# Will this change to a Trainium2 kernel pass its check?

The kernel runs 3 model parts in a row (vith, stable3, phimoe) on the 8 cores of one Trainium2 chip. It is written with Tile and Bass and kept as a source tree under src/, which a build step joins into one file. The check builds it, runs it in the instruction-level simulator with the race detector on, and compares the outputs with a reference. The source before the change passes.

## The change

~~~diff
--- a/src/common/rank0.py
+++ b/src/common/rank0.py
@@ -9,11 +9,11 @@
 class Rank0:
     def __init__(self, env):
         self.env, self.waiting = env, []
-    def publish(self, out, mine, first, tiles):
+    def publish(self, out, mine, first, tiles, col=0):
         env, (rows, width) = self.env, mine.shape
         env.arena.count += 1
         whole = env.nc.dram_tensor(f"rows_{env.arena.count}", [CORES * rows, width], BF16)
-        to = out[128 * first:128 * (first + tiles), :].rearrange("(i r b) d -> r i b d", r=CORES, b=16)
+        to = out[128 * first:128 * (first + tiles), col:col + width].rearrange("(i r b) d -> r i b d", r=CORES, b=16)
         with env.tc.collective(replica_groups=GROUPS, shared_outs=[whole[:, :]], sems=1, stream=f"rank0.{env.arena.count}") as cc:
             for arm in env.tc.SwitchCoreId([POOL], n=ARMS):
                 rank = arm.logical % CORES
--- a/src/phimoe/config.py
+++ b/src/phimoe/config.py
@@ -1,5 +1,9 @@
 TOKENS, DIM, KT = 256, 2048, 16
-EXPERTS, FF, FT, FW = 2, 448, 4, 112
+EXPERTS, FF = 2, 448
+CHUNK, CHUNKS = 64, TOKENS // 64
 EPS = 1e-6
 OWN = 32
+FT = 7
+HALVES = 2
+HALF = DIM // HALVES
 
--- a/src/phimoe/down.py
+++ /dev/null
@@ -1,17 +0,0 @@
-from src.common import mm
-from src.common.exchange import Exchange
-from src.phimoe import config as c
-def open_exchange(env):
-    env.got_moe = env.place("phimoe.got")
-    env.moves["y2"] = Exchange(env, env.got_moe)
-def run(env):
-    part = env.place("phimoe.part")
-    for i in range(2):
-        for n in range(4):
-            cols = slice(n * 512, (n + 1) * 512)
-            ps = env.bank(4 + n, [128, 512], name="down3")
-            mm.group(env, ps[:], [(env.hidT3[:, e * c.FT + f, i * 128:(i + 1) * 128], env.w_down3[e][:, f, cols])
-                                  for e in range(c.EXPERTS) for f in range(c.FT)])
-            mm.copy(env, "act" if n % 2 else "dve", part[:, i, cols], ps[:])
-    env.moves["y2"].scatter(part, "R (S b) i d -> S (R b) i d", b=16)
-
--- /dev/null
+++ b/src/phimoe/expert.py
@@ -0,0 +1,38 @@
+from concourse import mybir
+from src.common import mm, norm, turn
+from src.phimoe import config as c
+ACT = mybir.ActivationFunctionType
+def gather(env, sel, banks):
+    hT = env.place("phimoe.hT")
+    for first in range(0, c.KT, 4):
+        ps = env.bank(banks[first // 4 % len(banks)], [128, 4, 2 * c.CHUNK], name="hT3")
+        for n in range(4):
+            mm.group(env, ps[:, n, :], [(turn.features(env.h_all[:, i, :], c.KT, first + n), sel[:, i, :]) for i in range(2)])
+        for n in range(4):
+            k = first + n
+            norm.gain_bias(env, "act" if n % 2 else "dve", hT[:, k, :], ps[:, n, :], env.consts.column("phimoe_g_m", k), env.consts.column("phimoe_b_m", k))
+    return hT
+def hidden(env, e, hT, bank):
+    nc, w = env.nc, env.w_in[e][:].rearrange("p k (j m) -> p k m j", m=c.FT)
+    ps = env.bank(bank, [128, c.FT, c.CHUNK], name="up3")
+    for m in range(c.FT):
+        mm.group(env, ps[:, m, :], [(w[:, k, m, :], hT[:, k, e * c.CHUNK:(e + 1) * c.CHUNK]) for k in range(c.KT)])
+    silu, hid = env.place("phimoe.silu", e), env.place("phimoe.hid", e)
+    for odd in range(2):
+        rows, n = slice(64 * odd, 64 * odd + 64), 4 - odd
+        nc.scalar.activation(silu[rows, 0:n, :], ps[0:64, odd::2, :], ACT.Silu)
+        nc.vector.tensor_mul(hid[rows, 0:n, :], silu[rows, 0:n, :], ps[64:128, odd::2, :])
+    return hid
+def down(env, hids, n, y, bank, engine):
+    cols = slice(n * 512, (n + 1) * 512)
+    ps = env.bank(bank, [2 * c.CHUNK, 512], name="down3")
+    for q in range(4):
+        rows = slice(0, 128 if q < 3 else 64)
+        for e, hid in enumerate(hids):
+            env.nc.tensor.matmul(ps[e * c.CHUNK:(e + 1) * c.CHUNK, :], hid[rows, q, :], env.w_down3[e][rows, q, cols], start=q == 0, stop=q == 3)
+    mm.copy(env, engine, y[:, cols], ps[:])
+def scatter(env, back, y, n, i, bank):
+    ps = env.bank(bank, [128, 512], name="back3")
+    env.nc.tensor.matmul(ps[:], back[:, i, :], y[:, n * 512:(n + 1) * 512], start=True, stop=True)
+    return ps
+
--- a/src/phimoe/hand.py
+++ b/src/phimoe/hand.py
@@ -1,25 +1,14 @@
-from src.common import mm, norm, turn
-from src.common.env import BF16, F32
+from src.common import norm
+from src.common.env import BF16
 from src.common.exchange import Exchange
 from src.phimoe import config as c
 def open_exchange(env):
-    env.hT3_all = env.place("phimoe.hT_all")
-    env.moves["hT3"] = Exchange(env, env.hT3_all)
+    env.h_all = env.place("phimoe.h_all")
+    env.moves["h"] = Exchange(env, env.h_all)
 def run(env):
-    nc, x2 = env.nc, env.y1[0][:, 0:c.DIM]
+    x2 = env.y1[0][:, 0:c.DIM]
     mean, rstd = norm.stats_of(env, [norm.pieces(x2, c.DIM, 512)], c.EPS)
-    hn, hT = env.place("phimoe.hn"), env.place("phimoe.hT")
+    hn = env.place("phimoe.hn")
     norm.normalize(env, hn[:], x2, mean, rstd)
-    pt = env.bank(0, [128, c.KT, c.OWN], BF16, "hT3")
-    for k in range(c.KT):
-        turn.block(env, pt[:, k, :], turn.features(hn, c.KT, k))
-    for k in range(c.KT):
-        norm.gain_bias(env, "act" if k % 2 else "dve", hT[:, k, :], pt[:, k, :], env.consts.column("phimoe_g_m", k), env.consts.column("phimoe_b_m", k))
-    env.moves["hT3"].gather(hT, "R p k j -> S p R k j")
-    env.gate_rows = env.place("phimoe.gate_rows")
-    for e in range(c.EXPERTS):
-        ps = env.bank(1 + e, [128, c.TOKENS], F32, "gate_row")
-        for i in range(2):
-            nc.tensor.matmul(ps[:, i * 128:(i + 1) * 128], env.gates[:, i, e:e + 1].to_broadcast([128, 128]), env.consts.ident[:], start=True, stop=True)
-        mm.copy(env, "act", env.gate_rows[:, e, :], ps[:])
+    env.moves["h"].gather(hn, "R (i b) d -> S (R b) i d", b=16)
 
--- /dev/null
+++ b/src/phimoe/layer.py
@@ -0,0 +1,37 @@
+from src.common import mm
+from src.common.exchange import Exchange
+from src.phimoe import config as c
+from src.phimoe import expert, route, spill
+def prepare(env):
+    route.slots(env, 7)
+    env.sel, env.back = route.select(env, 0, 6, 0)
+def open_exchanges(env):
+    env.got_moe = [env.place("phimoe.got", half) for half in range(c.HALVES)]
+    for half in range(c.HALVES):
+        env.moves["y2", half] = Exchange(env, env.got_moe[half])
+def run(env, filler):
+    over = env.nc.values_load(env.flag[0:1, 0:1], min_val=0, max_val=1)
+    hT = expert.gather(env, env.sel, (0, 1, 2, 3))
+    hids = [expert.hidden(env, e, hT, 4 + e) for e in range(c.EXPERTS)]
+    spill.run(env, over)
+    filler()
+    y = env.place("phimoe.y")
+    for half in range(c.HALVES):
+        part = env.place("phimoe.part", half)
+        for n in (2 * half, 2 * half + 1):
+            expert.down(env, hids, n, y, n % 2, "act")
+            for i in range(2):
+                ps = expert.scatter(env, env.back, y, n, i, 2 + (2 * n + i) % 4)
+                mm.copy(env, "act" if i else "dve", part[:, i, (n % 2) * 512:(n % 2) * 512 + 512], ps[:])
+        spill.add(env, over, part, half)
+        env.moves["y2", half].scatter(part, "R (S b) i d -> S (R b) i d", b=16)
+def reduce(env, half):
+    y2 = env.place("phimoe.y2", half)
+    for n in range(2):
+        ps, at = env.bank(2 * half + n, [c.OWN, 512], name="y2"), half * c.HALF + n * 512
+        env.nc.tensor.matmul(ps[:], env.consts.ident[0:c.OWN, 0:c.OWN], env.y1[0][:, at:at + 512], start=True, stop=False)
+        for i in range(2):
+            env.nc.tensor.matmul(ps[:], env.consts.window(i, c.OWN), env.got_moe[half][:, i, n * 512:(n + 1) * 512], start=False, stop=i == 1)
+        mm.copy(env, "act" if n else "dve", y2[:, n * 512:(n + 1) * 512], ps[:])
+    return y2
+
--- a/src/phimoe/load.py
+++ b/src/phimoe/load.py
@@ -2,19 +2,14 @@
 from src.phimoe import config as c
 from src.vith.load import rows_of
 PACKET = 2048
-def _experts(env, name):
-    ws = [env.place("phimoe." + name, e) for e in range(c.EXPERTS)]
-    return ws, [Load(w, (w[:], rows_of(env.ins["phimoe_" + name][e, :, :])), packet=PACKET) for e, w in enumerate(ws)]
-def gate(env):
-    env.w_gate, loads = _experts(env, "w_gate")
-    return loads
-def up(env):
-    env.w_up3, loads = _experts(env, "w_up")
-    return loads
+def up(env, e):
+    w = env.w_in[e] = env.place(f"phimoe.w_in.{e}")
+    return [Load(w, *((w[:, :, n * c.FF:(n + 1) * c.FF], rows_of(env.ins["phimoe_" + name][e, :, :])) for n, name in enumerate(("w_gate", "w_up"))))]
 def down(env):
     env.w_down3 = [env.place("phimoe.w_down", e) for e in range(c.EXPERTS)]
-    rows = [env.ins["phimoe_w_down"][e, :, :].rearrange("(k p) d -> k p d", p=c.FW) for e in range(c.EXPERTS)]
-    return [Load(w, *((w[:, f, :], rows[e][f, :, :]) for f in range(c.FT)), packet=PACKET) for e, w in enumerate(env.w_down3)]
+    rows = [env.ins["phimoe_w_down"][e, :, :].rearrange("(j m) d -> m j d", m=c.FT) for e in range(c.EXPERTS)]
+    return [Load(w, *((w[64 * (m % 2):64 * (m % 2) + 64, m // 2, :], rows[e][m, :, :]) for m in range(c.FT)), packet=PACKET)
+            for e, w in enumerate(env.w_down3)]
 def gates(env):
     g = env.gates = env.place("phimoe.gates")
     return [Load(g, (g[:], env.ins["phimoe_gates"][:, :].rearrange("(i p) e -> p i e", p=128)))]
--- a/src/phimoe/plan.py
+++ b/src/phimoe/plan.py
@@ -1,20 +1,30 @@
+from concourse import mybir
 from src.common.arena import Buf
 from src.common.env import BF16, F32, P
 from src.phimoe import config as c
+SLOTS = c.EXPERTS * c.CHUNK
 BUFFERS = (
-    Buf("phimoe.w_gate", (P, c.KT, c.FF), BF16, "vith.up.z", "phimoe.up", c.EXPERTS),
-    Buf("phimoe.w_up", (P, c.KT, c.FF), BF16, "stable3.qkv", "phimoe.up", c.EXPERTS),
-    Buf("phimoe.w_down", (c.FW, c.FT, c.DIM), BF16, "stable3.attn", "phimoe.down", c.EXPERTS),
-    Buf("phimoe.gates", (P, 2, c.EXPERTS), BF16, "start", "phimoe.up"),
-    Buf("phimoe.gate_rows", (P, c.EXPERTS, c.TOKENS), BF16, "phimoe.hand", "phimoe.up"),
+    Buf("phimoe.w_in.0", (P, c.KT, 2 * c.FF), BF16, "vith.up.z", "phimoe.up"),
+    Buf("phimoe.w_in.1", (P, c.KT, 2 * c.FF), BF16, "stable3.qkv", "phimoe.up"),
+    Buf("phimoe.w_down", (P, 4, c.DIM), BF16, "stable3.attn", "phimoe.down", c.EXPERTS),
+    Buf("phimoe.gates", (P, 2, c.EXPERTS), BF16, "start", "phimoe.down"),
+    Buf("phimoe.route", (P, 6, 2, c.EXPERTS), F32, "vith.up.z", "phimoe.down"),
+    Buf("phimoe.upper", (P, P), BF16, "start", "vith.down.z"),
+    Buf("phimoe.all_ones", (P, P), BF16, "start", "vith.down.z"),
+    Buf("phimoe.iota", (P, c.CHUNK), F32, "start", "phimoe.down"),
+    Buf("phimoe.sel", (P, 2, SLOTS), BF16, "vith.up.z", "phimoe.down", 2),
+    Buf("phimoe.spread", (P, 2, SLOTS), BF16, "vith.up.z", "phimoe.down"),
+    Buf("phimoe.back", (SLOTS, 2, P), BF16, "vith.up.z", "phimoe.down", 2),
+    Buf("phimoe.flag", (1, 1), mybir.dt.int32, "vith.up.z", "phimoe.down"),
     Buf("phimoe.hn", (c.OWN, c.DIM), BF16, "phimoe.hand", "phimoe.hand"),
-    Buf("phimoe.hT", (P, c.KT, c.OWN), BF16, "phimoe.hand", "phimoe.hand"),
-    Buf("phimoe.hT_all", (P, 8, c.KT, c.OWN), BF16, "stable3.first", "phimoe.up"),
-    Buf("phimoe.silu", (c.FW, c.TOKENS), F32, "phimoe.up", "phimoe.up", 2),
-    Buf("phimoe.hid", (c.FW, c.TOKENS), F32, "phimoe.up", "phimoe.up", 2),
-    Buf("phimoe.hidT", (c.FW, c.EXPERTS * c.FT, c.TOKENS), BF16, "phimoe.up", "phimoe.down"),
-    Buf("phimoe.part", (P, 2, c.DIM), BF16, "phimoe.down", "phimoe.reduce"),
-    Buf("phimoe.got", (P, 2, c.DIM), BF16, "phimoe.hand", "phimoe.reduce"),
-    Buf("phimoe.y2", (c.OWN, c.DIM), BF16, "phimoe.reduce", "phimoe.reduce"),
+    Buf("phimoe.h_all", (P, 2, c.DIM), BF16, "stable3.first", "phimoe.down"),
+    Buf("phimoe.hT", (P, c.KT, SLOTS), BF16, "phimoe.up", "phimoe.down"),
+    Buf("phimoe.silu", (P, 4, c.CHUNK), F32, "phimoe.up", "phimoe.down", c.EXPERTS),
+    Buf("phimoe.hid", (P, 4, c.CHUNK), BF16, "phimoe.up", "phimoe.down", c.EXPERTS),
+    Buf("phimoe.y", (SLOTS, c.DIM), BF16, "phimoe.down", "phimoe.down"),
+    Buf("phimoe.extra", (P, 2, c.DIM), BF16, "phimoe.up", "phimoe.down"),
+    Buf("phimoe.part", (P, 2, c.HALF), BF16, "phimoe.down", "phimoe.reduce", c.HALVES),
+    Buf("phimoe.got", (P, 2, c.HALF), BF16, "phimoe.hand", "phimoe.reduce", c.HALVES),
+    Buf("phimoe.y2", (c.OWN, c.HALF), BF16, "phimoe.reduce", "phimoe.reduce", c.HALVES),
 )
 
--- a/src/phimoe/reduce.py
+++ /dev/null
@@ -1,12 +0,0 @@
-from src.common import mm
-from src.phimoe import config as c
-def run(env):
-    y2 = env.place("phimoe.y2")
-    for n in range(4):
-        cols, ps = slice(n * 512, (n + 1) * 512), env.bank(n, [c.OWN, 512], name="y2")
-        env.nc.tensor.matmul(ps[:], env.consts.ident[0:c.OWN, 0:c.OWN], env.y1[0][:, cols], start=True, stop=False)
-        for i in range(2):
-            env.nc.tensor.matmul(ps[:], env.consts.window(i, c.OWN), env.got_moe[:, i, cols], start=False, stop=i == 1)
-        mm.copy(env, "act" if n % 2 else "dve", y2[:, cols], ps[:])
-    return y2
-
--- /dev/null
+++ b/src/phimoe/route.py
@@ -0,0 +1,44 @@
+from concourse import mybir
+from src.common import mm, turn
+from src.common.env import BF16, F32
+from src.phimoe import config as c
+OP = mybir.AluOpType
+AX = mybir.AxisListType
+GATE, MASK, POS, SLOT, TOTAL = range(5)
+def constants(env):
+    nc = env.nc
+    env.upper, env.all_ones, env.iota = env.place("phimoe.upper"), env.place("phimoe.all_ones"), env.place("phimoe.iota")
+    nc.gpsimd.memset(env.all_ones[:], 1.0)
+    nc.gpsimd.affine_select(out=env.upper[:], in_=env.all_ones[:], compare_op=OP.is_ge, fill=0.0, base=0, pattern=[[1, 128]], channel_multiplier=-1)
+    nc.gpsimd.iota(env.iota[:], pattern=[[1, c.CHUNK]], base=0, channel_multiplier=0, allow_small_or_imprecise_dtypes=True)
+def slots(env, bank):
+    nc, r = env.nc, env.place("phimoe.route")
+    env.route = r
+    mask = env.small.tile([128, 2, c.EXPERTS], BF16, name="gate_mask")
+    nc.vector.tensor_copy(r[:, GATE], env.gates[:])
+    nc.vector.tensor_scalar(r[:, MASK], r[:, GATE], 0.0, None, OP.not_equal)
+    nc.vector.tensor_copy(mask[:], r[:, MASK])
+    ps = env.bank(bank, [128, 3, c.EXPERTS], F32, "route")
+    for i in range(2):
+        mm.group(env, ps[:, i, :], [(env.upper[:], mask[:, i, :])] + [(env.all_ones[:], mask[:, x, :]) for x in range(i)])
+    mm.group(env, ps[:, 2, :], [(env.all_ones[:], mask[:, i, :]) for i in range(2)])
+    nc.vector.tensor_scalar_add(r[:, SLOT], ps[:, 0:2, :], -1.0)
+    most = env.small.tile([128, 1], F32, name="most")
+    nc.vector.tensor_reduce(most[:], ps[:, 2, :], axis=AX.X, op=OP.max)
+    env.flag = env.place("phimoe.flag")
+    nc.vector.tensor_scalar(env.flag[:], most[0:1, :], float(c.CHUNK), None, OP.is_gt)
+def select(env, chunk, bank, copy):
+    nc, r = env.nc, env.route
+    at = env.small.tile([128, 2, c.EXPERTS], F32, name="chunk_slot")
+    nc.vector.tensor_scalar_add(at[:], r[:, SLOT], float(-c.CHUNK * chunk))
+    sel, spread, back = env.place("phimoe.sel", copy), env.place("phimoe.spread"), env.place("phimoe.back", copy)
+    pt = env.bank(bank, [2 * c.CHUNK, 2, 128], BF16, "back")
+    for i in range(2):
+        for e in range(c.EXPERTS):
+            cols, one = slice(e * c.CHUNK, (e + 1) * c.CHUNK), slice(e, e + 1)
+            nc.vector.tensor_scalar(sel[:, i, cols], env.iota[:], at[:, i, one], r[:, MASK, i, one], OP.is_equal, OP.mult)
+            nc.vector.tensor_scalar_mul(spread[:, i, cols], sel[:, i, cols], r[:, GATE, i, one])
+        turn.block(env, pt[:, i, :], spread[:, i, :])
+    mm.copy(env, "dve", back[:], pt[:])
+    return sel, back
+
--- /dev/null
+++ b/src/phimoe/spill.py
@@ -0,0 +1,22 @@
+from src.phimoe import config as c
+from src.phimoe import expert, route
+def run(env, over):
+    env.extra = env.place("phimoe.extra")
+    with env.tc.If(over > 0, preferred_fallthrough_block=False, name="spill"):
+        for chunk in range(1, c.CHUNKS):
+            sel, back = route.select(env, chunk, 7, 1)
+            hT = expert.gather(env, sel, (2, 3))
+            hids = [expert.hidden(env, e, hT, 4 + e) for e in range(c.EXPERTS)]
+            y = env.place("phimoe.y")
+            for n in range(4):
+                expert.down(env, hids, n, y, 6, "dve")
+                for i in range(2):
+                    ps, out = expert.scatter(env, back, y, n, i, 7), env.extra[:, i, n * 512:(n + 1) * 512]
+                    if chunk == 1:
+                        env.nc.vector.tensor_copy(out, ps[:])
+                    else:
+                        env.nc.vector.tensor_add(out, out, ps[:])
+def add(env, over, part, half):
+    with env.tc.If(over > 0, preferred_fallthrough_block=False, name="spill_add"):
+        env.nc.vector.tensor_add(part[:], part[:], env.extra[:, :, half * c.HALF:(half + 1) * c.HALF])
+
--- a/src/phimoe/up.py
+++ /dev/null
@@ -1,19 +0,0 @@
-from concourse import mybir
-from src.common import mm
-from src.phimoe import config as c
-ACT = mybir.ActivationFunctionType
-def run(env):
-    nc = env.nc
-    env.hidT3 = env.place("phimoe.hidT")
-    for e in range(c.EXPERTS):
-        for f in range(c.FT):
-            n, cols = e * c.FT + f, slice(f * c.FW, (f + 1) * c.FW)
-            ps = env.bank(n % 4, [c.FW, 2, c.TOKENS], name="up3")
-            for m, w in enumerate((env.w_gate[e], env.w_up3[e])):
-                mm.group(env, ps[:, m, :], [(w[:, k, cols], env.hT3_all[:, :, k, :]) for k in range(c.KT)])
-            silu, hid = env.place("phimoe.silu", n % 2), env.place("phimoe.hid", n % 2)
-            nc.scalar.activation(silu[:], ps[:, 0, :], ACT.Silu)
-            nc.vector.tensor_mul(hid[:], silu[:], ps[:, 1, :])
-            nc.vector.tensor_mul(env.hidT3[:, n, :].rearrange("p (i r b) -> p r i b", i=2, r=8), hid[:].rearrange("p (r i b) -> p r i b", r=8, i=2),
-                                 env.gate_rows[0:c.FW, e, :].rearrange("p (i r b) -> p r i b", i=2, r=8))
-
--- a/src/schedule.py
+++ b/src/schedule.py
@@ -5,7 +5,7 @@
 from src.common.consts import Consts
 from src.common.rank0 import Rank0
 from src.common.stream import Stream
-from src.phimoe import down as moe_down, hand as moe_hand, load as moe_load, plan as moe_plan, reduce as moe_reduce, up as moe_up
+from src.phimoe import config as mc, hand as moe_hand, layer as moe, load as moe_load, plan as moe_plan, route
 from src.stable3 import fold, hand as lm_hand, layer, load as lm_load, oproj as lm_oproj, plan as lm_plan, reduce as lm_reduce
 from src.vith import attn, config as c, down, front, ln2, load, oproj, plan, reduce, up
 PE, ACT, DVE, POOL = (getattr(mybir.EngineType, name) for name in ("PE", "Activation", "DVE", "Pool"))
@@ -19,7 +19,7 @@
     env.arena = Arena(sbuf, psum, bufs, SBUF_BYTES)
     print("arena peak", env.arena.peak)
     env.stream, env.rank0, env.moves = Stream(env), Rank0(env), {}
-    env.x1, env.x1_parts, env.h2T_all, env.hidT, env.got, env.y0, env.got_mix, env.got3 = {}, {}, {}, {}, {}, {}, {}, {}
+    env.x1, env.x1_parts, env.h2T_all, env.hidT, env.got, env.y0, env.got_mix, env.got3, env.w_in = {}, {}, {}, {}, {}, {}, {}, {}, {}
     with tc.manual_schedule(engines={PE, ACT, DVE, POOL}):
         begin(env)
         vith(env)
@@ -38,6 +38,7 @@
         attn.open_exchange(env, g)
     k.rest()
     k.make_columns(1)
+    route.constants(env)
     fold.columns(env)
 def vith(env):
     front.run(env)
@@ -56,11 +57,12 @@
     oproj.piece(env, c.R, 1)
     oproj.piece(env, c.R, 2)
     h2 = ln2.normalize(env, c.R)
-    env.stream.start(moe_load.gate(env))
+    env.stream.start(moe_load.up(env, 0))
     up.run(env, c.Z, [lambda: ln2.turned(env, c.R, h2), lambda: ln2.keep(env, c.R)], fold.weight_steps(env))
     lm_hand.open_exchanges(env)
     down.open_exchanges(env, c.R)
     layer.begin(env)
+    moe.prepare(env)
     sums = reduce.Reduce(env, c.Z, (0, 1, 2))
     down.run(env, c.Z, [lambda m=m: sums.begin(m) for m in range(3)])
     up.run(env, c.R)
@@ -69,7 +71,7 @@
     lm_hand.run(env, env.y0[c.Z], 6)
     down.run(env, c.R)
 def stable3(env):
-    env.stream.start(moe_load.up(env))
+    env.stream.start(moe_load.up(env, 1))
     lm_oproj.open_exchanges(env, 0)
     moe_hand.open_exchange(env)
     env.rank0.publish(env.outs[0], env.y0[c.Z], 2, 4)
@@ -80,16 +82,15 @@
     lm_reduce.run(env, env.y0[c.Z], 0, (0, 1, 2, 3))
     layer.second_oproj(env, 0)
     moe_hand.run(env)
-    moe_down.open_exchange(env)
+    moe.open_exchanges(env)
     env.rank0.publish(env.outs[0], env.y0[c.R], 0, 2)
     layer.second_oproj(env, 1)
 def phimoe(env):
-    moe_up.run(env)
     env.rank0.publish(env.outs[1], env.y1[0], 0, 2)
-    lm_reduce.run(env, env.y0[c.Z], 1, (4, 5, 6, 7))
-    moe_down.run(env)
+    moe.run(env, lambda: lm_reduce.run(env, env.y0[c.Z], 1, (4, 5, 6, 7)))
     env.rank0.publish(env.outs[1], env.y1[1], 2, 2)
     env.rank0.store()
-    env.rank0.publish(env.outs[2], moe_reduce.run(env), 0, 2)
+    for half in range(mc.HALVES):
+        env.rank0.publish(env.outs[2], moe.reduce(env, half), 0, 2, half * mc.HALF)
     env.rank0.store()
 
~~~

## Review

The diff replaces the phimoe buffers with new Buf entries that name phases such as "vith.up.z" and "phimoe.down", and places them through env.place. Which lines of src/ define place, bank, Buf and Arena, and where is a phase name turned into a lifetime?

~~~text
$ grep -rnE 'def |class |PHASES|STEPS|SBUF_BYTES|steps' src/common
src/common/mm.py:3:def group(env, out, pairs):
src/common/mm.py:6:def copy(env, engine, out, x):
src/common/clock.py:10:def at(stage):
src/common/turn.py:1:def block(env, out, x):
src/common/turn.py:4:def features(x, tiles, k):
src/common/norm.py:5:def pieces(x, width, step):
src/common/norm.py:7:def stats_of(env, xs, eps):
src/common/norm.py:19:def shift_of(env, mean, rstd):
src/common/norm.py:24:def normalize(env, out, x, mean, rstd):
src/common/norm.py:26:def apply(env, engine, out, x, scale, shift):
src/common/norm.py:31:def gain_bias(env, engine, out, x, gain, bias):
src/common/rank0.py:7:def _engines(arm, rank):
src/common/rank0.py:9:class Rank0:
src/common/rank0.py:10:    def __init__(self, env):
src/common/rank0.py:12:    def publish(self, out, mine, first, tiles):
src/common/rank0.py:31:    def store(self):
src/common/arena.py:8:class Buf:
src/common/arena.py:16:    def bytes(self):
src/common/arena.py:22:    def life(self):
src/common/arena.py:24:def _fit(bufs):
src/common/arena.py:37:def solve(bufs, limit):
src/common/arena.py:47:class Arena:
src/common/arena.py:48:    def __init__(self, sbuf, psum, bufs, limit):
src/common/arena.py:54:    def place(self, name, copy=0):
src/common/arena.py:60:    def bank(self, first, shape, dtype, name="ps"):
src/common/stream.py:1:class Load:
src/common/stream.py:2:    def __init__(self, tile, *pieces, queue="sync", packet=None):
src/common/stream.py:4:class Stream:
src/common/stream.py:5:    def __init__(self, env):
src/common/stream.py:7:    def start(self, loads):
src/common/consts.py:25:class Consts:
src/common/consts.py:27:    def __init__(self, env):
src/common/consts.py:36:    def rest(self):
src/common/consts.py:49:    def _ones_at(self, ap, firsts):
src/common/consts.py:53:    def _mask(self, tile, rows, cols):
src/common/consts.py:58:    def window(self, index, width):
src/common/consts.py:60:    def columns_load(self, part):
src/common/consts.py:73:    def make_columns(self, part):
src/common/consts.py:77:    def first_column(self, name):
src/common/consts.py:84:    def column(self, name, k):
(55 lines in all)
~~~

The grep placed Buf, its life, solve, Arena, place and bank in src/common/arena.py lines 8 to 60, and at(stage) in src/common/clock.py. How do place and bank create the tiles that the diff asks for, and do they release the old one, refuse a second place of the same copy, or let tiles overlap?

~~~text
$ cat -n src/common/arena.py | sed -n '1,75p'
1	import random
2	from dataclasses import dataclass
3	from concourse import mybir
4	from src.common import clock
5	BANK = 2048
6	GRAIN = 64
7	@dataclass(frozen=True)
8	class Buf:
9	    name: str
10	    shape: tuple
11	    dtype: object
12	    first: str
13	    last: str
14	    copies: int = 1
15	    @property
16	    def bytes(self):
17	        n = mybir.dt.size(self.dtype)
18	        for d in self.shape[1:]:
19	            n *= d
20	        return -(-n // GRAIN) * GRAIN
21	    @property
22	    def life(self):
23	        return clock.at(self.first), clock.at(self.last)
24	def _fit(bufs):
25	    placed, offsets = [], {}
26	    for b in bufs:
27	        size, (lo, hi) = b.bytes * b.copies, b.life
28	        assert lo <= hi, f"{b.name}: lives backwards"
29	        at = 0
30	        for o, n in sorted((o, n) for o, n, (s, e) in placed if s <= hi and lo <= e):
31	            if at + size <= o:
32	                break
33	            at = max(at, o + n)
34	        placed.append((at, size, (lo, hi)))
35	        offsets[b.name] = at
36	    return offsets, max(o + n for o, n, _ in placed)
37	def solve(bufs, limit):
38	    rng = random.Random(1)
39	    by_size = sorted(bufs, key=lambda b: (-b.bytes * b.copies, b.name))
40	    best = _fit(by_size)
41	    for _ in range(400):
42	        if best[1] <= limit:
43	            break
44	        best = min(best, _fit(sorted(by_size, key=lambda b: -b.bytes * b.copies * rng.uniform(0.5, 2))), key=lambda f: f[1])
45	    assert best[1] <= limit, f"the buffers need {best[1]} bytes of {limit}"
46	    return best
47	class Arena:
48	    def __init__(self, sbuf, psum, bufs, limit):
49	        self.sbuf, self.psum = sbuf, psum
50	        self.bufs = {b.name: b for b in bufs}
51	        assert len(self.bufs) == len(bufs), "two buffers of one name"
52	        self.offsets, self.peak = solve(bufs, limit)
53	        self.count = 0
54	    def place(self, name, copy=0):
55	        b = self.bufs[name]
56	        assert 0 <= copy < b.copies
57	        self.count += 1
58	        label = f"{name.replace('.', '_')}_{self.count}"
59	        return self.sbuf.tile(list(b.shape), b.dtype, name=label, tag=label, offset=self.offsets[name] + copy * b.bytes)
60	    def bank(self, first, shape, dtype, name="ps"):
61	        self.count += 1
62	        label = f"{name}_{self.count}"
63	        return self.psum.tile(list(shape), dtype, name=label, tag=label, offset=first * BANK)
~~~

Arena.place and bank make a fresh tile at a fixed offset each time, and only the declared phases of a Buf keep two buffers apart, so a tile placed outside its declared phases may share bytes with a live one. In which order does src/schedule.py call the stages of the diff's hunk?

~~~text
$ cat -n src/schedule.py | sed -n '1,80p'
1	import concourse.bass as bass
2	from concourse import mybir
3	from src.common import attend, consts
4	from src.common.arena import Arena
5	from src.common.consts import Consts
6	from src.common.rank0 import Rank0
7	from src.common.stream import Stream
8	from src.phimoe import down as moe_down, hand as moe_hand, load as moe_load, plan as moe_plan, reduce as moe_reduce, up as moe_up
9	from src.stable3 import fold, hand as lm_hand, layer, load as lm_load, oproj as lm_oproj, plan as lm_plan, reduce as lm_reduce
10	from src.vith import attn, config as c, down, front, ln2, load, oproj, plan, reduce, up
11	PE, ACT, DVE, POOL = (getattr(mybir.EngineType, name) for name in ("PE", "Activation", "DVE", "Pool"))
12	SBUF_BYTES = 205 * 1024
13	def run(env, stack):
14	    tc, nc = env.tc, env.nc
15	    bufs = consts.BUFFERS + plan.BUFFERS + lm_plan.BUFFERS + moe_plan.BUFFERS
16	    sbuf = stack.enter_context(tc.tile_pool(name="arena", bufs=1))
17	    psum = stack.enter_context(tc.tile_pool(name="banks", bufs=1, space=bass.MemoryType.PSUM))
18	    env.small = stack.enter_context(tc.tile_pool(name="small", bufs=4))
19	    env.arena = Arena(sbuf, psum, bufs, SBUF_BYTES)
20	    print("arena peak", env.arena.peak)
21	    env.stream, env.rank0, env.moves = Stream(env), Rank0(env), {}
22	    env.x1, env.x1_parts, env.h2T_all, env.hidT, env.got, env.y0, env.got_mix, env.got3 = {}, {}, {}, {}, {}, {}, {}, {}
23	    with tc.manual_schedule(engines={PE, ACT, DVE, POOL}):
24	        begin(env)
25	        vith(env)
26	        stable3(env)
27	        phimoe(env)
28	def begin(env):
29	    env.consts = k = Consts(env)
30	    env.stream.start([k.columns_load(0)] + load.first(env) + [k.columns_load(1)] + lm_load.qkv(env) + load.rest(env) + lm_load.rest(env)
31	                     + moe_load.gates(env))
32	    load.own_rows(env)
33	    env.qkT = env.place("vith.qkT")
34	    attend.pad(env, env.qkT, 2)
35	    k.make_columns(0)
36	    front.begin(env)
37	    for g in c.GROUPS:
38	        attn.open_exchange(env, g)
39	    k.rest()
40	    k.make_columns(1)
41	    fold.columns(env)
42	def vith(env):
43	    front.run(env)
44	    for g in c.GROUPS:
45	        ln2.open_exchanges(env, g)
46	    attn.run(env, fold.Bias(env, (attend.MIX, *attend.WEIGHTS)).steps())
47	    for g in c.GROUPS:
48	        oproj.begin(env, g)
49	    for n in range(3):
50	        oproj.piece(env, c.Z, n)
51	    down.open_exchanges(env, c.Z)
52	    h2 = ln2.normalize(env, c.Z)
53	    oproj.piece(env, c.R, 0)
54	    ln2.turned(env, c.Z, h2)
55	    ln2.keep(env, c.Z)
56	    oproj.piece(env, c.R, 1)
57	    oproj.piece(env, c.R, 2)
58	    h2 = ln2.normalize(env, c.R)
59	    env.stream.start(moe_load.gate(env))
60	    up.run(env, c.Z, [lambda: ln2.turned(env, c.R, h2), lambda: ln2.keep(env, c.R)], fold.weight_steps(env))
61	    lm_hand.open_exchanges(env)
62	    down.open_exchanges(env, c.R)
63	    layer.begin(env)
64	    sums = reduce.Reduce(env, c.Z, (0, 1, 2))
65	    down.run(env, c.Z, [lambda m=m: sums.begin(m) for m in range(3)])
66	    up.run(env, c.R)
67	    for m in range(3):
68	        sums.finish(m)
69	    lm_hand.run(env, env.y0[c.Z], 6)
70	    down.run(env, c.R)
71	def stable3(env):
72	    env.stream.start(moe_load.up(env))
73	    lm_oproj.open_exchanges(env, 0)
74	    moe_hand.open_exchange(env)
75	    env.rank0.publish(env.outs[0], env.y0[c.Z], 2, 4)
76	    layer.first_half(env, reduce.Reduce(env, c.R, (6, 7, 6)).all)
77	    env.stream.start(moe_load.down(env))
78	    lm_oproj.open_exchanges(env, 1)
79	    layer.second_half(env)
80	    lm_reduce.run(env, env.y0[c.Z], 0, (0, 1, 2, 3))
~~~

The arena lines left open how clock.at orders the stage names, which decides whether two Buf lives meet. In src/common/clock.py, which stages are listed, in which order, and do all names used by the diff's plan, such as "phimoe.down" and "vith.down.z", stand there?

~~~text
$ cat -n src/common/clock.py | sed -n '1,20p'
1	STAGES = (
2	    "start",
3	    "vith.qkv", "vith.attn.z", "vith.attn.r",
4	    "vith.oproj.z", "vith.ln2.z", "vith.oproj.r", "vith.ln2.r",
5	    "vith.up.z", "vith.down.z", "vith.up.r", "vith.reduce.z", "stable3.hand", "vith.down.r",
6	    "stable3.qkv", "stable3.first", "stable3.attn", "phimoe.hand",
7	    "phimoe.up", "stable3.reduce", "phimoe.down", "phimoe.reduce",
8	    "end",
9	)
10	def at(stage):
11	    return STAGES.index(stage)
~~~

clock.py lists all the stage names that the plan uses. Hazards now open: spill.run re-places phimoe.hid copies 0 and 1 while the outer hids await down; spill's banks; values_load's engines; matmul output at partition 64; arena and small-pool size; rank0's strided store. Where does lib/concourse handle tiles with an offset, their overlap and release?

~~~text
$ grep -rnE 'overlap|released|def release|def tile\(|deadlock|Deadlock|offset: (int|Optional)|def manual_schedule|def values_load|class TilePool|class .*Pool' lib/concourse
(library or docs, not printed)
~~~

That grep pointed to lib/concourse/tile_scheduler.py lines 95 to 142, where a scheduling frame with work that stays parked raises a deadlock that can list slot waits; it did not show how offset tiles release. Which docs pages say when a tile's slot is released, what a second tile at the same bytes waits for, and how an If body counts?

~~~text
$ grep -rnE 'offset=|slot.*(wait|release|free)|releas.*(tile|slot)|stale tile|cycle of waits|use after|tc\.If\b.*(tile|pool|alloc)|never frees' docs
(library or docs, not printed)
~~~

The grep pointed to docs/trainium-docs/programming-models/02-tile.md, lines 48 to 65 on offset tiles and line 206 on written order, where the compile stops if the slot an instruction needs can be freed only by one written after it on its own engine. What exactly does a tile at the same offset wait for, and what does the page say of reading the older tile afterwards, as moe.run does with hids?

~~~text
$ cat -n docs/trainium-docs/programming-models/02-tile.md | sed -n '44,68p'
(library or docs, not printed)
~~~

The page showed that a first write waits for the last use of tiles written earlier on its bytes, and that a tile written before an If and used inside it stops the compile if the body also writes a second tile that shares its bytes; outer hids are used after the If instead. Before scheduling, the arena must fit 205 * 1024 bytes: which Bufs, lives and sizes stand in src/?

~~~text
$ grep -rnE '^ *Buf\(|_FAR =|^[A-Z, ]+ = ' src
src/main.py:5:ALL = ("core_a", "core_b", "hbm")
src/stable3/config.py:1:TOKENS, DIM, HALF = 512, 2560, 1280
src/stable3/config.py:2:TILES, KT = 4, HALF // 128
src/stable3/config.py:3:HEADS, HD, ROPE = 4, 80, 10
src/stable3/config.py:4:WIDTH = HEADS * HD
src/stable3/config.py:5:EPS, SCALE = 1e-6, 0.111803399
src/stable3/config.py:6:OWN = 64
src/stable3/config.py:7:MIX = ((0, 128), (128, 128), (256, 64))
src/stable3/config.py:8:PT = (0, 512, 896, 1152, 1280)
src/stable3/hand.py:6:N = c.KT // 2
src/stable3/layer.py:4:OUT = (4, 5, 6, 7)
src/stable3/attn.py:4:PAIR = 2
src/stable3/plan.py:4:BUFFERS = (
src/stable3/plan.py:5:    Buf("stable3.w_lo", (P, 3, c.KT, c.WIDTH), BF16, "start", "stable3.first"),
src/stable3/plan.py:6:    Buf("stable3.w_hi", (P, 3, c.KT, c.WIDTH), BF16, "start", "vith.down.z"),
src/stable3/plan.py:7:    Buf("stable3.b_cols", (P, 2 * c.KT, 32), BF16, "start", "vith.qkv"),
src/stable3/plan.py:8:    Buf("stable3.bias", (P, 3 * c.WIDTH), BF16, "start", "stable3.first"),
src/stable3/plan.py:9:    Buf("stable3.w_o", (P, 3, c.DIM), BF16, "start", "phimoe.hand"),
src/stable3/plan.py:10:    Buf("stable3.trig", (P, 2, c.TILES, c.ROPE), BF16, "start", "stable3.first"),
src/stable3/plan.py:11:    Buf("stable3.zn", (c.OWN, c.HALF), BF16, "stable3.hand", "stable3.hand"),
src/stable3/plan.py:12:    Buf("stable3.zT", (P, c.KT // 2, c.OWN), BF16, "stable3.hand", "stable3.hand", 2),
src/stable3/plan.py:13:    Buf("stable3.zT_all", (P, 8, c.KT // 2, c.OWN), BF16, "vith.up.z", "stable3.qkv", 2),
src/stable3/plan.py:14:    Buf("stable3.hT", (P, c.KT, P), BF16, "stable3.hand", "stable3.first", c.TILES),
src/stable3/plan.py:15:    Buf("stable3.qk", (P, 2 * c.HEADS, c.HD), BF16, "stable3.qkv", "stable3.first", 4),
src/stable3/plan.py:16:    Buf("stable3.turned", (P, 4, 2 * c.HEADS, c.ROPE), BF16, "stable3.qkv", "stable3.first", 2),
src/stable3/plan.py:17:    Buf("stable3.v", (P, c.TILES, c.HEADS, c.HD + 1), BF16, "vith.down.z", "stable3.attn"),
src/stable3/plan.py:18:    Buf("stable3.qkT", (P, 2 * c.HEADS, c.TOKENS), BF16, "vith.down.z", "stable3.attn"),
src/stable3/plan.py:19:    Buf("stable3.pT", (P, c.HEADS, c.PT[-1]), BF16, "stable3.first", "stable3.attn"),
src/stable3/plan.py:20:    Buf("stable3.mix", (P, c.WIDTH), BF16, "stable3.first", "stable3.attn", 2),
src/stable3/plan.py:21:    Buf("stable3.mixT", (P, 3, c.TOKENS), BF16, "vith.down.z", "phimoe.hand"),
src/stable3/plan.py:22:    Buf("stable3.part.0", (P, 2, c.DIM // 2), BF16, "stable3.first", "phimoe.hand", 2),
src/stable3/plan.py:23:    Buf("stable3.got.0", (P, 2, c.DIM // 2), BF16, "vith.up.r", "phimoe.hand", 2),
src/stable3/plan.py:24:    Buf("stable3.part.1", (P, 2, c.DIM // 2), BF16, "stable3.attn", "stable3.reduce", 2),
src/stable3/plan.py:25:    Buf("stable3.got.1", (P, 2, c.DIM // 2), BF16, "stable3.attn", "stable3.reduce", 2),
src/stable3/plan.py:26:    Buf("stable3.y1.0", (32, c.DIM), BF16, "phimoe.hand", "phimoe.reduce"),
src/stable3/plan.py:27:    Buf("stable3.y1.1", (32, c.DIM), BF16, "stable3.reduce", "phimoe.reduce"),
src/stable3/fold.py:5:OP = mybir.AluOpType
src/stable3/fold.py:6:ACT = mybir.ActivationFunctionType
src/stable3/fold.py:7:STRIP = 32
src/stable3/oproj.py:4:CUTS = ((0, 512), (512, 512), (1024, 256))
(144 lines in all)
~~~

The Buf list answers the arena question as far as its lines reach. The diff's hidden multiplies silu at partition 64 with PSUM at 64 and reads PSUM 0 to 63 for silu at 64, and down's matmul writes from partition 64. Where does lib/concourse/bass.py check start partitions, and could it refuse these before scheduling?

~~~text
$ grep -rnE 'start.?partition|same partition|partition_start|base.?partition|start_part' lib/concourse/bass.py
(library or docs, not printed)
~~~

The arena fit is still open until every other Buf life is printed; stable3's were listed, vith's were not. Which vith tiles, with which lives, lie beside the diff's buffers from vith.up.z to phimoe.down, so that the 3 KB or so of new routing tiles can be weighed?

~~~text
$ grep -rnE 'Buf\(' src/vith/plan.py
5:    Buf("vith.x", (P, c.DIM), BF16, "start", "vith.qkv", 6),
6:    Buf("vith.xn", (P, c.DIM), BF16, "vith.qkv", "vith.qkv", 4),
7:    Buf("vith.hT", (P, c.KT, c.TOKENS), BF16, "vith.qkv", "vith.qkv"),
8:    Buf("vith.w_qkv", (P, 3, c.KT, 160), BF16, "start", "vith.qkv"),
9:    Buf("vith.b_qkv", (1, c.QKV), BF16, "start", "vith.qkv"),
10:    Buf("vith.qk", (P, 320), BF16, "vith.qkv", "vith.qkv", 3),
11:    Buf("vith.v", (P, c.TILES, c.HEADS, c.HD + 1), BF16, "vith.qkv", "vith.attn.r"),
12:    Buf("vith.qkT", (P, 4, c.TOKENS), BF16, "start", "vith.attn.r"),
13:    Buf("vith.mix", (P, 160), BF16, "vith.attn.z", "vith.attn.r", 3),
14:    Buf("vith.w_oA", (P, 8, c.DIM), BF16, "start", "vith.oproj.r"),
15:    Buf("vith.w_oB", (P, 2, c.DIM), BF16, "start", "vith.oproj.r"),
16:    Buf("vith.b_o", (1, c.DIM), BF16, "start", "vith.oproj.r"),
17:    Buf("vith.b_down", (1, c.DIM), BF16, "start", "stable3.first"),
18:    Buf("vith.w_up", (P, c.KT, c.FF), BF16, "start", "vith.up.r"),
19:    Buf("vith.w_down", (P, c.FT, c.DIM), BF16, "start", "vith.down.r"),
26:        Buf(g.buf("pT"), (P, c.HEADS, c.TILES, g.tokens), BF16, "vith.attn.z", at("attn")),
27:        Buf(g.buf("mixA"), (P, 8, g.own), BF16, at("attn"), at("oproj")),
28:        Buf(g.buf("mixB"), (32, 8, g.own), BF16, at("attn"), at("oproj")),
29:        Buf(g.buf("gotA"), (P, 8, g.own), BF16, "start", at("oproj")),
30:        Buf(g.buf("gotB"), (P, 2, g.own), BF16, "start", at("oproj")),
31:        Buf(g.buf("x_own"), (g.own, c.DIM), BF16, "start", at("oproj")),
32:        Buf(g.buf("x1_hi"), (g.own, c.DIM), BF16, at("oproj"), at("reduce")),
33:        Buf(g.buf("x1_lo"), (g.own, c.DIM), BF16, at("oproj"), at("reduce")),
34:        Buf(g.buf("h2"), (g.own, c.DIM), BF16, at("ln2"), at("ln2")),
35:        Buf(g.buf("h2T"), (P, c.KT // 2, g.own), BF16, at("ln2"), at("ln2"), 2),
36:        Buf(g.buf("h2T_all"), (P, 8, c.KT // 2, g.own), BF16, "vith.attn.z", at("up"), 2),
37:        Buf(g.buf("hidT"), (P, c.FT, g.tokens), BF16, at("up"), at("down")),
38:        Buf(g.buf("part"), (P, g.tiles, 512), BF16, at("down"), at("reduce"), 3),
39:        Buf(g.buf("got"), (P, g.tiles, 512), BF16, "vith.ln2.z", at("reduce"), 3),
40:        Buf(g.buf("y0"), (g.own, c.DIM), BF16, "vith.ln2.r", last),
~~~

vith.w_up, vith.w_down and h2T_all are listed lives beside the new tiles. The hid hazard weighs more. The earlier grep pointed to line 206 of 02-tile.md: what does that page say of written order under tc.manual_schedule and slots that a later instruction frees?

~~~text
$ cat -n docs/trainium-docs/programming-models/02-tile.md | sed -n '194,212p'
(library or docs, not printed)
~~~

The partition question is still open: bass.py's printed lines held no rule for silu at partition 64 read from PSUM at 0, nor for a matmul output at partition 64. Which docs lines state whether two operands or an output may start at different partitions, so that a refusal ahead of the scheduler can be weighed?

~~~text
$ grep -rnE '(different|same|differing) (start )?partition|start partition|partitions? (0, )?32,? ?(/|,|or)? ?64' docs
(library or docs, not printed)
~~~

The docs answered both questions: an If keeps its place in an ordered region and its body is ordered, and the compile stops if the slot an instruction needs can be freed only by one written after it on its own engine; the SBUF-input rule and the column tile do not forbid the new partition starts. The arena fit, the small pool and values_load remain open. Does the changed build find the phimoe.hid cycle?

## Verdict

1. The change routes tokens into 64-slot chunks. moe.run computes hids with expert.hidden, then calls spill.run and the filler, and reads hids in expert.down last.
2. spill.run calls the same expert.hidden(env, e, ...) inside tc.If, which places phimoe.hid copy e again. The Buf has c.EXPERTS = 2 copies, and arena.py line 59 puts a copy at offsets[name] + copy * bytes, so the inner and outer tiles share every byte. sel and back use separate copies (0 outside, 1 inside); hid does not.
3. Before the change, hid tiles were consumed by the multiply that followed each of them, and no later reader crossed a second placement.
4. Tile makes the first inner write, on DVE, wait for the outer tile's last use (02-tile.md line 48). That use is the PE matmul in expert.down after the If. schedule.py line 23 orders PE and DVE, and an If keeps its place with its body ordered (line 204). The inner PE down matmuls need the inner hid and stand before the outer ones: PE waits on itself (line 206). This decides the answer: deadlock, whether or not the branch is taken.
5. Outer sel, hT, silu and spread have their last use before the If by the diff's order. Two PSUM groups in down lie at different column starts (01-tensor-engine.md lines 431-432).
6. Open: the arena fit, the small pool, values_load's engines and rank0's strided store; a failure in any of these seems less likely.

Forecast: deadlock.

## The check

~~~text
tile_stack_vith_stable3_phimoe.py: 42 modules, 1400 lines
E   concourse.bass_interp.DeadlockException: Deadlock detected!
E   Tile phimoe_hid_360_3199 (needed by I-3014, BassTileConditionalBlock from src/phimoe/spill.py:5) is waiting for a slot of tag 'phimoe_hid_360' (without tag= or offset=, a tile's tag is its name) of pool 'arena' (bufs=1); live tiles on the bytes of that tag's free slots: phimoe_hid_344_2889.
E   If tiles on the same bytes must be live at the same time, give one of them other bytes, for example with offset= or a larger ring window.
Core 0 deadlocked waiting for tile slot phimoe_hid_360_3199 (space=SB, bytes=65536, tag=Some("phimoe_hid_360_arena_95")) in I-3014
(cores stuck: [0]; every core's waits and its program are in check.log)
1 failed
~~~

## Finding the cause

The build confirmed the cycle: phimoe_hid_360, asked for by the If at spill.py:5, waits for the bytes of live phimoe_hid_344. Giving the inner tiles other bytes needs room below 209920. Which arena peak does check.log print, and which tiles does it show as live or waiting, beside hid?

~~~text
$ grep -rnE 'arena peak|phimoe_(hid|y|silu|hT|extra)_|stable3_(got|part)_1|live tiles' check.log
4455:Core 0 deadlocked waiting for tile slot phimoe_hid_360_3199 (space=SB, bytes=65536, tag=Some("phimoe_hid_360_arena_95")) in instruction I-3014
6520:I-3042: DVE TensorScalarPtr deps=[I-97,I-3035,I-3037,I-3039,I-3041,I-94,I-312] no_sync_deps=[I-3031,I-2732] out=[sym_ap(phimoe_hT_353_3032)] in=[sym_ap(hT3_354_3033), sym_ap(columns_4_114), sym_ap(columns_4_114)] op0=AluOpType.mult reverse0=False op1=AluOpType.add reverse1=False apply_transpose=False is_tensor_sca
6521:I-3043: ACT Activation deps=[I-97,I-3042,I-3037,I-3039,I-3041,I-94,I-312] out=[sym_ap(phimoe_hT_353_3032)] in=[sym_ap(hT3_354_3033), sym_ap(columns_4_114), sym_ap(columns_4_114), 0] func=ActivationFunctionType.Identity  layer=timed_kernel
6522:I-3044: DVE TensorScalarPtr deps=[I-97,I-3039,I-3043,I-3041,I-94,I-312] no_sync_deps=[I-3042] out=[sym_ap(phimoe_hT_353_3032)] in=[sym_ap(hT3_354_3033), sym_ap(columns_4_114), sym_ap(columns_4_114)] op0=AluOpType.mult reverse0=False op1=AluOpType.add reverse1=False apply_transpose=False is_tensor_scalar_addr=False
6523:I-3045: ACT Activation deps=[I-97,I-3042,I-3044,I-94,I-3041,I-312] no_sync_deps=[I-3043] out=[sym_ap(phimoe_hT_353_3032)] in=[sym_ap(hT3_354_3033), sym_ap(columns_4_114), sym_ap(columns_4_114), 0] func=ActivationFunctionType.Identity  layer=timed_kernel
6532:I-3055: DVE TensorScalarPtr deps=[I-97,I-3048,I-3050,I-3052,I-3054,I-94,I-312] no_sync_deps=[I-3044] out=[sym_ap(phimoe_hT_353_3032)] in=[sym_ap(hT3_355_3046), sym_ap(columns_4_114), sym_ap(columns_4_114)] op0=AluOpType.mult reverse0=False op1=AluOpType.add reverse1=False apply_transpose=False is_tensor_scalar_add
6533:I-3056: ACT Activation deps=[I-97,I-3055,I-3050,I-3052,I-3054,I-94,I-312] no_sync_deps=[I-3045] out=[sym_ap(phimoe_hT_353_3032)] in=[sym_ap(hT3_355_3046), sym_ap(columns_4_114), sym_ap(columns_4_114), 0] func=ActivationFunctionType.Identity  layer=timed_kernel
6534:I-3057: DVE TensorScalarPtr deps=[I-97,I-3052,I-3054,I-3056,I-94,I-312] no_sync_deps=[I-3055] out=[sym_ap(phimoe_hT_353_3032)] in=[sym_ap(hT3_355_3046), sym_ap(columns_4_114), sym_ap(columns_4_114)] op0=AluOpType.mult reverse0=False op1=AluOpType.add reverse1=False apply_transpose=False is_tensor_scalar_addr=False
6535:I-3058: ACT Activation deps=[I-97,I-3055,I-3057,I-94,I-3054,I-312] no_sync_deps=[I-3056] out=[sym_ap(phimoe_hT_353_3032)] in=[sym_ap(hT3_355_3046), sym_ap(columns_4_114), sym_ap(columns_4_114), 0] func=ActivationFunctionType.Identity  layer=timed_kernel
6544:I-3068: DVE TensorScalarPtr deps=[I-97,I-3061,I-3063,I-3065,I-3067,I-94,I-312] no_sync_deps=[I-3057] out=[sym_ap(phimoe_hT_353_3032)] in=[sym_ap(hT3_356_3059), sym_ap(columns_4_114), sym_ap(columns_4_114)] op0=AluOpType.mult reverse0=False op1=AluOpType.add reverse1=False apply_transpose=False is_tensor_scalar_add
[cut]
~~~

check.log prints a peak of 207808, so 2112 bytes remain below 209920, and line 4455 names the tile slot that instruction I-3014 waits for. The plan also lets phimoe.y start at phimoe.down although the spill places it earlier. Do the lines around 6041 show I-3014 waiting for the slot of any tile other than hid?

~~~text
$ cat -n check.log | sed -n '6038,6050p'
6038	I-92: DVE br target=tile_context_88_test_tile_stack_vith_stable3_phimoe  layer=timed_kernel
6039	I-93:  SP br target=tile_context_88_test_tile_stack_vith_stable3_phimoe  layer=timed_kernel
6040	tile_context_88_test_tile_stack_vith_stable3_phimoe:
6043	critical_136_stream1_inner:
6044	I-138: ACT DMACopy out=[sym_ap(raw_5_115)] in=[sym_ap(vith_g_a)] queue=qActDynamicHW mode=Copy oob_is_err=True cce_op=AluOpType.bypass single_packet=False ant_dge_precooked=True  update:S[load_1_0]+=16 layer=timed_kernel
6045	I-139: ACT DMACopy no_sync_deps=[I-138] out=[sym_ap(raw_5_115)] in=[sym_ap(vith_b_a)] queue=qActDynamicHW mode=Copy oob_is_err=True cce_op=AluOpType.bypass single_packet=False ant_dge_precooked=True  update:S[load_1_0]+=16 layer=timed_kernel
6046	I-140:  SP DMACopy out=[sym_ap(vith_x_6_116)] in=[sym_ap(vith_x)] queue=qSPDynamicHW mode=Copy oob_is_err=True cce_op=AluOpType.bypass single_packet=False ant_dge_precooked=True  update:S[load_1_1]+=16 layer=timed_kernel
6047	I-141:  SP DMACopy out=[sym_ap(vith_x_7_117)] in=[sym_ap(vith_x)] queue=qSPDynamicHW mode=Copy oob_is_err=True cce_op=AluOpType.bypass single_packet=False ant_dge_precooked=True  update:S[load_1_2]+=16 layer=timed_kernel
6048	I-142:  SP DMACopy out=[sym_ap(vith_x_8_118)] in=[sym_ap(vith_x)] queue=qSPDynamicHW mode=Copy oob_is_err=True cce_op=AluOpType.bypass single_packet=False ant_dge_precooked=True  update:S[load_1_3]+=16 layer=timed_kernel
6049	I-143:  SP DMACopy out=[sym_ap(vith_x_9_119)] in=[sym_ap(vith_x)] queue=qSPDynamicHW mode=Copy oob_is_err=True cce_op=AluOpType.bypass single_packet=False ant_dge_precooked=True  update:S[load_1_4]+=16 layer=timed_kernel
6050	I-144:  SP DMACopy out=[sym_ap(vith_w_qkv_12_122)] in=[sym_ap(vith_w_q)] queue=qSPDynamicHW mode=Copy oob_is_err=True cce_op=AluOpType.bypass single_packet=False ant_dge_precooked=True  update:S[load_1_5]+=16 layer=timed_kernel
~~~

Beside the release waits of I-3014, the bytes of phimoe.y matter, because the spill writes it before the filler reads stable3's later tiles. Do lines of check.log other than instruction operands name slots, offsets or live tiles of phimoe_y, stable3_part_1 or stable3_got_1?

~~~text
$ grep -rnE '(TileRelease|BassTile|TileAlloc|slot).*(phimoe_y_|phimoe_hid_|stable3_part_1|stable3_got_1)' check.log
4455:Core 0 deadlocked waiting for tile slot phimoe_hid_360_3199 (space=SB, bytes=65536, tag=Some("phimoe_hid_360_arena_95")) in instruction I-3014
7544:I-5390:  SP TileRelease deps=[I-3359,I-3345,I-3375,I-3331,I-3361,I-3325,I-3347,I-3377,I-3363,I-3201,I-3341,I-3327,I-3357,I-3379,I-3203,I-3343,I-3373,I-3329] name=phimoe_hid_360_3199  layer=timed_kernel
7547:I-5393:  SP TileRelease deps=[I-3348,I-3326,I-3378,I-3342,I-3320,I-3364,I-3328,I-3380,I-3358,I-3344,I-3322,I-3374,I-3330,I-3360,I-3346,I-3376,I-3332,I-3362] name=phimoe_hid_363_3318  layer=timed_kernel
7548:I-5394:  SP TileRelease deps=[I-3370,I-3381,I-3367,I-3338,I-3349,I-3386,I-3335,I-3383,I-3354,I-3365,I-3351,I-3333] name=phimoe_y_364_3323  layer=timed_kernel
7573:I-5419:  SP TileRelease deps=[I-3746,I-3702,I-3732,I-3718,I-3748,I-3704,I-3734,I-3720,I-3698,I-3750,I-3574,I-3714,I-3736,I-3700,I-3752,I-3730,I-3576,I-3716] name=phimoe_hid_388_3572  layer=timed_kernel
7576:I-5422:  SP TileRelease deps=[I-3735,I-3721,I-3699,I-3751,I-3715,I-3693,I-3737,I-3701,I-3753,I-3731,I-3717,I-3695,I-3747,I-3703,I-3733,I-3719,I-3749,I-3705] name=phimoe_hid_391_3691  layer=timed_kernel
7577:I-5423:  SP TileRelease deps=[I-3724,I-3706,I-3743,I-3754,I-3740,I-3711,I-3722,I-3759,I-3708,I-3756,I-3738,I-3727] name=phimoe_y_392_3696  layer=timed_kernel
7602:I-5448:  SP TileRelease deps=[I-3949,I-4089,I-4119,I-4075,I-4105,I-4091,I-4121,I-4077,I-4107,I-4093,I-4071,I-4123,I-4087,I-3947,I-4109,I-4073,I-4125,I-4103] name=phimoe_hid_416_3945  layer=timed_kernel
7605:I-5451:  SP TileRelease deps=[I-4122,I-4078,I-4108,I-4072,I-4094,I-4124,I-4110,I-4088,I-4066,I-4074,I-4104,I-4126,I-4090,I-4068,I-4120,I-4076,I-4106,I-4092] name=phimoe_hid_419_4064  layer=timed_kernel
7606:I-5452:  SP TileRelease deps=[I-4111,I-4100,I-4097,I-4079,I-4116,I-4127,I-4113,I-4084,I-4095,I-4132,I-4081,I-4129] name=phimoe_y_420_4069  layer=timed_kernel
8936:E   Tile phimoe_hid_360_3199 (needed by I-3014, BassTileConditionalBlock from src/phimoe/spill.py:5) is waiting for a slot of tag 'phimoe_hid_360' (without tag= or offset=, a tile's tag is its name) of pool 'arena' (bufs=1); live tiles on the bytes of that tag's free slots: phimoe_hid_344_2889.
~~~

Line 4455 names hid as the slot that I-3014 waits for, and the lines printed from 6038 to 6050 show no other; the release lines print phimoe_y but give no offsets, so whether y shares bytes with a stable3 tile stays open. sel has two copies, so the outer sel can survive a spill placed ahead of the outer gather. Does running the spill there end the cycle?

The message names phimoe_hid_360, needed by I-3014, the If at src/phimoe/spill.py:5, waiting for the bytes of live phimoe_hid_344. moe.run in src/phimoe/layer.py calls expert.hidden for both experts first, then spill.run, and reads those hids in expert.down after the If. expert.hidden inside the spill places phimoe.hid copy e again at the same arena offset, because the Buf has c.EXPERTS copies and none for the spill. The If cannot start until the outer hid is released, and that release follows PE matmuls written after the If. The line that sets it off is spill.run(env, over), standing between the making and the use of hids. sel and back keep a second copy for the spill; hid keeps none.

~~~diff
--- a/src/phimoe/layer.py
+++ b/src/phimoe/layer.py
@@ -11,9 +11,9 @@
         env.moves["y2", half] = Exchange(env, env.got_moe[half])
 def run(env, filler):
     over = env.nc.values_load(env.flag[0:1, 0:1], min_val=0, max_val=1)
+    spill.run(env, over)
     hT = expert.gather(env, env.sel, (0, 1, 2, 3))
     hids = [expert.hidden(env, e, hT, 4 + e) for e in range(c.EXPERTS)]
-    spill.run(env, over)
     filler()
     y = env.place("phimoe.y")
     for half in range(c.HALVES):
~~~

The build likely gets past spill.py:5, since no outer hid is live when the If starts and the outer sel and back lie in copy 0. The check likely passes; the remaining doubt is phimoe.y, whose declared life starts after the spill writes it, and whose bytes were not printed.

~~~text
tile_stack_vith_stable3_phimoe.py: 42 modules, 1400 lines
E   concourse.bass_interp.DeadlockException: Deadlock detected!
E   Tile phimoe_y_353_3032 (needed by I-3042, InstTensorCopy from src/common/mm.py:10) is waiting for a slot of tag 'phimoe_y_353' (without tag= or offset=, a tile's tag is its name) of pool 'arena' (bufs=1); live tiles on the bytes of that tag's free slots: phimoe_w_in_1_220_1532.
E   If tiles on the same bytes must be live at the same time, give one of them other bytes, for example with offset= or a larger ring window.
Core 0 deadlocked waiting for tile slot phimoe_y_353_3032 (space=SB, bytes=524288, tag=Some("phimoe_y_353_arena_95")) in I-3042
(cores stuck: [0]; every core's waits and its program are in check.log)
1 failed
~~~

The reorder ended the wait of phimoe_hid at spill.py:5; now phimoe_y_353, first written by the copy at mm.py:10, waits for phimoe_w_in_1_220 on its bytes. The plan keeps w_in.1 until phimoe.up and starts y at phimoe.down. Does a life of phimoe.y from phimoe.up let the build finish?

The message names phimoe_y_353, needed by I-3042, the copy at src/common/mm.py:10 that expert.down makes, waiting for live phimoe_w_in_1_220. In src/phimoe/plan.py the change declares phimoe.y from phimoe.down to phimoe.down, while phimoe.w_in.1 ends at phimoe.up, so the arena may put both on the same bytes. The spill, however, places y during phimoe.up: its first chunk writes y, and chunks 2 and 3, then the outer expert.hidden, still read w_in.1. The write of y waits for those reads, and they are written after it in the ordered region. The line that sets it off is the Buf of phimoe.y with phimoe.down as its first stage; the spill needs it from phimoe.up.

~~~diff
--- a/src/phimoe/plan.py
+++ b/src/phimoe/plan.py
@@ -21,7 +21,7 @@
     Buf("phimoe.hT", (P, c.KT, SLOTS), BF16, "phimoe.up", "phimoe.down"),
     Buf("phimoe.silu", (P, 4, c.CHUNK), F32, "phimoe.up", "phimoe.down", c.EXPERTS),
     Buf("phimoe.hid", (P, 4, c.CHUNK), BF16, "phimoe.up", "phimoe.down", c.EXPERTS),
-    Buf("phimoe.y", (SLOTS, c.DIM), BF16, "phimoe.down", "phimoe.down"),
+    Buf("phimoe.y", (SLOTS, c.DIM), BF16, "phimoe.up", "phimoe.down"),
     Buf("phimoe.extra", (P, 2, c.DIM), BF16, "phimoe.up", "phimoe.down"),
     Buf("phimoe.part", (P, 2, c.HALF), BF16, "phimoe.down", "phimoe.reduce", c.HALVES),
     Buf("phimoe.got", (P, 2, c.HALF), BF16, "phimoe.hand", "phimoe.reduce", c.HALVES),
~~~

The arena likely still fits 209920 bytes, because phimoe.y adds 4096 bytes at phimoe.up and stable3.reduce, where fewer large tiles live than earlier. With y off the bytes of w_in.1 the build likely finishes and the check likely passes.

~~~text
tile_stack_vith_stable3_phimoe.py: 42 modules, 1400 lines
Relative error of output 0 in the simulator: 3.463e-03
Relative error of output 1 in the simulator: 5.075e-03
Relative error of output 2 in the simulator: 6.137e-03
1 passed
~~~

The fix was run again with one part left out at a time (lines of the changed kernel):
- src/phimoe/layer.py:14: needed; without it: E   AttributeError: 'common_env__Env' object has no attribute 'extra'
- src/phimoe/layer.py:16: needed; without it: E   concourse.bass_interp.DeadlockException: Deadlock detected!
- src/phimoe/plan.py:24: needed; without it: E   concourse.bass_interp.DeadlockException: Deadlock detected!

## Why

Two builds deadlocked in Tile's scheduler. In the first, moe.run in src/phimoe/layer.py made the outer phimoe.hid tiles, called spill.run, and read them later in expert.down; the spill places the same copies, and the If at spill.py:5 waited for live phimoe_hid_344. With spill.run moved first, phimoe_y_353 waited for live phimoe_w_in_1_220: later spill chunks and the outer expert.hidden still read w_in.1. Beginning phimoe.y at phimoe.up in src/phimoe/plan.py, besides the move, made the check pass; no run tried it with spill.run only in its old place.

The first try slipped in leaving the life of phimoe.y unchanged: its bytes were also those of w_in.1.

In the two failing builds a tile waited for bytes of another still live with uses written later; neither clash exists in the source before the change or in the passing version.

Read before the verdict: src/common/arena.py:1-75, src/schedule.py:1-80, src/common/clock.py:1-20, docs/trainium-docs/programming-models/02-tile.md:44-68, docs/trainium-docs/programming-models/02-tile.md:194-212.
